# Will this change to a Trainium2 kernel pass its check?

The kernel runs 3 model parts in a row (whispe, codegen350, persimmon) on the 8 cores of one Trainium2 chip. It is written with Tile and Bass and kept as a source tree under src/, which a build step joins into one file. The check builds it, runs it in the instruction-level simulator with the race detector on, and compares the outputs with a reference. The source before the change passes.

## The change

~~~diff
--- a/src/common/ffn.py
+++ b/src/common/ffn.py
@@ -14,8 +14,8 @@
         per = 512 // n
         blocks = h.shape[2]
         for first in range(0, self.hid.shape[1], group):
-            ps = k.banks.f32(self.name, self.bank + first // per, group // per)
-            at = [ps[:, i // per, n * (i % per) : n * (i % per + 1)] for i in range(group)]
+            ps = [k.banks.f32(f"{self.name}{i}", self.bank + first // per + i) for i in range(group // per)]
+            at = [ps[i // per][:, 0, n * (i % per) : n * (i % per + 1)] for i in range(group)]
             for kb in range(blocks):
                 if self.before and first == 0:
                     self.before(kb)
@@ -24,8 +24,8 @@
                         at[i], lhsT=self.w[:, kb, PARTS * m : PARTS * (m + 1)], rhs=h[:, :, kb, :],
                         start=kb == 0 and i % per == 0, stop=kb == blocks - 1, skip_group_check=per > 1,
                     )
-                    if kb == blocks - 1:
-                        self.ready.append((m, at[i]))
+                    if kb == blocks - 1 and i % per == per - 1:
+                        self.ready += [(m - d, at[i - d]) for d in reversed(range(per))]
                     yield
     def step(self, count):
         for _ in range(count):
--- a/src/persimmon/plan.py
+++ b/src/persimmon/plan.py
@@ -9,7 +9,7 @@
 WORK = [
     Buffer("p.z", (64, 1024), BF16, "p.norm", "p.norm"),
     Buffer("p.zl", (128, 8, 32), BF16, "p.norm", "p.up"),
-    Buffer("p.row", (1, 1024), F32, "w.out", "w.out"),
+    Buffer("p.row", (1, 1024), F32, "c.qkv", "c.qkv"),
     Buffer("p.part2", (128, 1024), BF16, "w.up", "c.norm"),
     Buffer("p.relu", (128, 2, 256), F32, "p.up", "p.up"),
     Buffer("p.hid", (128, 8, 256), BF16, "p.up", "p.down"),
--- a/src/schedule.py
+++ b/src/schedule.py
@@ -56,7 +56,8 @@
 def behind_tile(k, j):
     if j:
         w_down.send(k, 0 if j == 1 else j, j + 1)
-        p_fold.weights(k, 3 + j)
+    if j < 3:
+        p_fold.weights(k, 2 + j)
 def nothing():
     pass
 def run(k):
@@ -70,7 +71,7 @@
     c_rotary.tables(k)
     w_out.prepare(k)
     fold = p_fold.Fold(k, 6)
-    fold.step(12)
+    fold.step(4)
     w_out.project(k, w.LEAD, 2)
     fold.step(10)
     w_out.measure(k, w.LEAD)
@@ -79,29 +80,27 @@
     w_out.project(k, w.TRAIL, 0)
     fold.step(10)
     w_out.measure(k, w.TRAIL)
-    fold.turn(4)
-    w_up.start(k, w.LEAD, "e.h0", 4, 2).run()
+    w_up.start(k, w.LEAD, "e.h0", 2, 2).run()
     k.take("p.part2")
     fold_weights(k, range(2))
     w_out.send(k, w.TRAIL, 2, "e.h1", "w.hl1")
     w_out.keep(k, w.TRAIL)
     k.stream.run_behind(p_plan.DOWN_LOADS[:2], k["w.arrived0"])
-    fold_weights(k, range(2, 4))
-    w_down.run(k, LEAD, (2, 4, 6, 2), lambda j: behind_tile(k, j))
-    trail = w_up.start(k, w.TRAIL, "e.h1", 0, 4)
-    trail.run()
+    w_down.run(k, LEAD, (0, 2, 4, 0), lambda j: behind_tile(k, j))
+    w_up.start(k, w.TRAIL, "e.h1", 2, 4).run()
     k.nc.scalar.preload_act_table_set(EXP_SET)
     k.take_rows("w.y", w.MINE)
-    w_hand.total(k, w.LEAD, LEAD, 2)
+    w_hand.total(k, w.LEAD, LEAD, 0)
     c_norm.norm(k)
-    w_down.run(k, TRAIL, (4, 6), lambda j: None)
+    w_down.run(k, TRAIL, (2, 4), lambda j: None)
     c_norm.send(k, 0)
-    fold_weights(k, range(7, 8))
+    fold_weights(k, range(5, 8))
     w_hand.store(k, w.LEAD)
     c_attend.prepare(k)
     k.take_rows("c.y", c.MINE.stop)
-    warm(k, 7, 24)
-    c_qkv.project(k, 4)
+    fold.step(8)
+    warm(k, 5, 14)
+    c_qkv.project(k, 1)
     k.stream.run_behind(p_plan.DOWN_LOADS[2:], k["c.arrived"])
     w_down.send(k, 4, 6, k["c.arrived"])
     w_hand.to_rank0(k, w.LEAD)
@@ -109,6 +108,7 @@
     lead.step(4)
     c_qkv.turns(k, 2, lambda: lead.step(10))
     c_qkv.values(k, 4)
+    fold.turn(5)
     c_attend.maxima(k, 1, lambda: lead.step(4))
     lead.step(32)
     c_attend.weights(k, 1, lambda: trail.step(6))
~~~

## Review

The diff moves banks in src/schedule.py, splits one bank tile in src/common/ffn.py and re-stages p.row. The first question is the order of src/schedule.py, around which every hunk turns: with which bank is Fold made, and how is it stepped?

~~~text
$ cat -n src/schedule.py | sed -n '1,80p'
1	from src.codegen350 import attend as c_attend
2	from src.codegen350 import config as c
3	from src.codegen350 import down as c_down
4	from src.codegen350 import ffn_up as c_up
5	from src.codegen350 import hand_over as c_hand
6	from src.codegen350 import norm_in as c_norm
7	from src.codegen350 import plan as c_plan
8	from src.codegen350 import qkv as c_qkv
9	from src.codegen350 import rotary as c_rotary
10	from src.common import landing
11	from src.common.norms import EXP_SET
12	from src.common.transpose import warm
13	from src.persimmon import down as p_down
14	from src.persimmon import ffn_up as p_up
15	from src.persimmon import finish as p_finish
16	from src.persimmon import fold as p_fold
17	from src.persimmon import norm_in as p_norm
18	from src.persimmon import plan as p_plan
19	from src.whispe import attend as w_attend
20	from src.whispe import config as w
21	from src.whispe import ffn_down as w_down
22	from src.whispe import ffn_up as w_up
23	from src.whispe import hand_over as w_hand
24	from src.whispe import norm_in as w_norm
25	from src.whispe import out_proj as w_out
26	from src.whispe import plan as w_plan
27	from src.whispe import qkv as w_qkv
28	STAGES = (
29	    "start", "w.norm", "w.qkv", "w.values", "w.attend", "w.out", "w.up", "w.down", "w.hand", "c.norm", "w.late", "c.qkv", 
30	    "c.attend", "c.up", "c.down", "w.last", "c.hand", "p.norm", "c.late", "p.up", "p.down", "p.finish", "end",
31	)
32	LEAD, TRAIL = range(4), range(4, 6)
33	C_LEAD, C_TRAIL = range(2, 4), range(2)
34	def shards():
35	    return {**w_plan.SHARDS, **c_plan.SHARDS, **p_plan.SHARDS}
36	def buffers(tables):
37	    weights = [*w_plan.WEIGHTS, *c_plan.WEIGHTS, *p_plan.WEIGHTS]
38	    return [*tables, *landing.BUFFERS, *weights, *w_plan.WORK, *c_plan.WORK, *p_plan.WORK]
39	def load(k):
40	    group = []
41	    w_norm.load(k)
42	    for one in (w_qkv.load, w_out.load, w_hand.load, c_norm.load, c_hand.load, p_finish.load):
43	        one(k, group)
44	    k.nc.scalar.preload_act_table_set(EXP_SET)
45	    k.stream.run(w_plan.LOADS)
46	    k.stream.small(k.nc.sync, group)
47	    k.stream.run(c_plan.LOADS)
48	    for one in (w_up.load, c_up.load, p_up.load):
49	        one(k)
50	    w_attend.prepare(k)
51	    k.take_rows("w.xl", w.MINE)
52	    k.consts.late()
53	def fold_weights(k, blocks):
54	    for fb in blocks:
55	        p_fold.weights(k, fb)
56	def behind_tile(k, j):
57	    if j:
58	        w_down.send(k, 0 if j == 1 else j, j + 1)
59	        p_fold.weights(k, 3 + j)
60	def nothing():
61	    pass
62	def run(k):
63	    w_norm.run(k, w_qkv.Projections(k).step)
64	    k.stream.run(p_plan.UP_LOADS)
65	    k.local_rows(k["w.xl"], k.ins["whispe_x"], w.TILES)
66	    c_rotary.load(k)
67	    p_norm.load(k)
68	    w_attend.run(k)
69	    k.consts.selectors()
70	    c_rotary.tables(k)
71	    w_out.prepare(k)
72	    fold = p_fold.Fold(k, 6)
73	    fold.step(12)
74	    w_out.project(k, w.LEAD, 2)
75	    fold.step(10)
76	    w_out.measure(k, w.LEAD)
77	    w_out.send(k, w.LEAD, 4, "e.h0", "w.hl0")
78	    w_out.keep(k, w.LEAD)
79	    w_out.project(k, w.TRAIL, 0)
80	    fold.step(10)
~~~

Lines 72 to 80 show Fold made with bank 6 and stepped 12, 10 and 10 in the old source; the lines after 80 are not yet shown. What follows to the end of run, and which calls name banks between the new fold.step(8) and fold.turn(5)?

~~~text
$ cat -n src/schedule.py | sed -n '80,150p'
80	    fold.step(10)
81	    w_out.measure(k, w.TRAIL)
82	    fold.turn(4)
83	    w_up.start(k, w.LEAD, "e.h0", 4, 2).run()
84	    k.take("p.part2")
85	    fold_weights(k, range(2))
86	    w_out.send(k, w.TRAIL, 2, "e.h1", "w.hl1")
87	    w_out.keep(k, w.TRAIL)
88	    k.stream.run_behind(p_plan.DOWN_LOADS[:2], k["w.arrived0"])
89	    fold_weights(k, range(2, 4))
90	    w_down.run(k, LEAD, (2, 4, 6, 2), lambda j: behind_tile(k, j))
91	    trail = w_up.start(k, w.TRAIL, "e.h1", 0, 4)
92	    trail.run()
93	    k.nc.scalar.preload_act_table_set(EXP_SET)
94	    k.take_rows("w.y", w.MINE)
95	    w_hand.total(k, w.LEAD, LEAD, 2)
96	    c_norm.norm(k)
97	    w_down.run(k, TRAIL, (4, 6), lambda j: None)
98	    c_norm.send(k, 0)
99	    fold_weights(k, range(7, 8))
100	    w_hand.store(k, w.LEAD)
101	    c_attend.prepare(k)
102	    k.take_rows("c.y", c.MINE.stop)
103	    warm(k, 7, 24)
104	    c_qkv.project(k, 4)
105	    k.stream.run_behind(p_plan.DOWN_LOADS[2:], k["c.arrived"])
106	    w_down.send(k, 4, 6, k["c.arrived"])
107	    w_hand.to_rank0(k, w.LEAD)
108	    lead, trail = c_up.start(k, c.LEAD, 0), c_up.start(k, c.TRAIL, 2)
109	    lead.step(4)
110	    c_qkv.turns(k, 2, lambda: lead.step(10))
111	    c_qkv.values(k, 4)
112	    c_attend.maxima(k, 1, lambda: lead.step(4))
113	    lead.step(32)
114	    c_attend.weights(k, 1, lambda: trail.step(6))
115	    c_attend.values(k, 1)
116	    trail.step(32)
117	    lead.store()
118	    trail.store()
119	    k.nc.scalar.preload_act_table_set(EXP_SET)
120	    c_attend.maxima(k, 0, nothing)
121	    c_down.run(k, 2, 0)
122	    c_attend.weights(k, 0, nothing)
123	    c_down.run(k, 3, 2)
124	    c_attend.values(k, 0)
125	    w_hand.total(k, w.TRAIL, TRAIL, 0)
126	    w_hand.store(k, w.TRAIL)
127	    c_down.run(k, 0, 4)
128	    w_hand.to_rank0(k, w.TRAIL)
129	    c_hand.total(k, c.LEAD, C_LEAD, 0)
130	    p_norm.norm(k)
131	    c_down.run(k, 1, 2)
132	    p_norm.send(k, 4)
133	    c_hand.store(k, c.LEAD)
134	    c_hand.to_rank0(k, c.LEAD)
135	    p_up.run(k)
136	    c_hand.total(k, c.TRAIL, C_TRAIL, 6)
137	    c_hand.store(k, c.TRAIL)
138	    c_hand.to_rank0(k, c.TRAIL)
139	    w_hand.to_output(k, w.LEAD, LEAD, k["p.arrived"])
140	    w_hand.to_output(k, w.TRAIL, TRAIL, k["p.arrived"])
141	    c_hand.to_output(k, c.LEAD, C_LEAD, k["p.arrived"])
142	    c_hand.to_output(k, c.TRAIL, C_TRAIL)
143	    p_down.run(k)
144	    p_finish.run(k)
~~~

Lines 84 to 143 give the order: after warm and c_qkv.project comes c_up, and its steps surround the new fold.turn(5). The import at line 16 leads to src/persimmon/fold.py. Which banks and which SBUF tiles does Fold touch in step, turn and weights, and what must be done before turn?

~~~text
$ cat -n src/persimmon/fold.py | sed -n '1,80p'
1	from src.common.types import ALU, F32, PARTS
2	BLOCKS, HALVES = 8, 2
3	def block(k, half, fb):
4	    return k[f"p.wup{2 * half + fb // 4}"][:, fb % 4, :]
5	class Fold:
6	    def __init__(self, k, bank):
7	        self.k, self.row = k, k.banks.pair("p_row", bank)
8	        self.products = self._products()
9	    def _products(self):
10	        k, last = self.k, HALVES * BLOCKS - 1
11	        for i in range(last + 1):
12	            half, fb = divmod(i, BLOCKS)
13	            for n, ps in enumerate(self.row):
14	                k.nc.tensor.matmul(
15	                    ps[:1, 0, :], lhsT=k["p.bm"][:, half, fb : fb + 1], rhs=block(k, half, fb)[:, 512 * n : 512 * (n + 1)],
16	                    start=i == 0, stop=i == last,
17	                )
18	                yield
19	    def step(self, count):
20	        for _ in range(count):
21	            next(self.products, None)
22	    def turn(self, bank):
23	        k, nc, row = self.k, self.k.nc, self.k.take("p.row")
24	        for n, ps in enumerate(self.row):
25	            nc.scalar.copy(out=row[:, 512 * n : 512 * (n + 1)], in_=ps[:1, 0, :])
26	        ps = k.banks.f32("p_column", bank)
27	        for m in range(BLOCKS):
28	            nc.tensor.matmul(
29	                ps[:, 0, m : m + 1], lhsT=row[:, PARTS * m : PARTS * (m + 1)], rhs=k.consts.one[:], start=True, stop=True
30	            )
31	        k.live["p.bias"] = k.small.tile([PARTS, BLOCKS], F32, name="p_bias", bufs=1)
32	        nc.vector.tensor_tensor(out=k["p.bias"][:], in0=ps[:, 0, :BLOCKS], in1=k["p.bup"][:], op=ALU.add)
33	def weights(k, fb):
34	    one, two, part = block(k, 0, fb), block(k, 1, fb), k["p.part2"]
35	    gains = [k["p.gm"][:, half, fb : fb + 1] for half in range(HALVES)]
36	    k.nc.vector.tensor_scalar(out=part[:], in0=two, scalar1=gains[1], scalar2=None, op0=ALU.mult)
37	    k.nc.vector.scalar_tensor_tensor(out=one, in0=one, scalar=gains[0], in1=part[:], op0=ALU.mult, op1=ALU.add)
~~~

In fold.py lines 11 to 17 the 32 products run half 0 first, so 4+10+10=24 cover half 0 and blocks 0 to 3 of half 1; line 36 only reads half 1 and line 37 overwrites half 0, so the delayed eight still read raw half 1. Open hazards: lifetimes of p.wup, p.bm and p.row, banks 6 and 7 held long, and shared banks elsewhere. How long does src/persimmon/plan.py keep those tiles?

~~~text
$ cat -n src/persimmon/plan.py | sed -n '1,60p'
1	from src.common.arena import Buffer
2	from src.common.stream import Load, whole
3	from src.common.types import AXES, BF16, F32
4	SHARDS = {"persimmon_w_up": (None, AXES), "persimmon_b_up": (AXES,), "persimmon_w_down": (AXES, None)}
5	WEIGHTS = [
6	    *(Buffer(f"p.wup{i}", (128, 4, 1024), BF16, "w.qkv", "p.up") for i in range(4)),
7	    *(Buffer(f"p.wdn{i}", (128, 2, 2048), BF16, ("w.up", "c.qkv")[i // 2], "p.down") for i in range(4)),
8	]
9	WORK = [
10	    Buffer("p.z", (64, 1024), BF16, "p.norm", "p.norm"),
11	    Buffer("p.zl", (128, 8, 32), BF16, "p.norm", "p.up"),
12	    Buffer("p.row", (1, 1024), F32, "w.out", "w.out"),
13	    Buffer("p.part2", (128, 1024), BF16, "w.up", "c.norm"),
14	    Buffer("p.relu", (128, 2, 256), F32, "p.up", "p.up"),
15	    Buffer("p.hid", (128, 8, 256), BF16, "p.up", "p.down"),
16	    Buffer("p.part", (128, 2, 2048), BF16, "p.down", "p.finish"),
17	    Buffer("p.y", (64, 2048), BF16, "p.finish", "p.finish"),
18	]
19	def _up(i):
20	    half, first = i // 2, 4 * (i % 2)
21	    def source(ins):
22	        rows = ins["persimmon_w_up"].rearrange("(h p k) n -> h p k n", h=2, k=8)
23	        return rows[half][:, first : first + 4, :]
24	    return Load(f"p.wup{i}", whole, source)
25	def _down(i):
26	    return Load(f"p.wdn{i}", whole, lambda ins: ins["persimmon_w_down"].rearrange("(m p) n -> p m n", p=128)[:, 2 * i : 2 * i + 2, :])
27	UP_LOADS = [_up(i) for i in range(4)]
28	DOWN_LOADS = [_down(i) for i in range(4)]
~~~

plan.py lines 6 to 13 keep p.wup0 to p.wup3 from w.qkv to p.up, which closes their lifetime; p.bm is not listed there, and p.row is taken in Fold.turn (fold.py line 23). Which Buffer entries name the c. stages, and which lines define or call banks and take?

~~~text
$ grep -rnE 'Buffer\(.*"(w\.late|c\.norm|c\.qkv|c\.attend|c\.up|w\.hand|w\.down|w\.up|w\.last|c\.down)"|def (take|take_rows|f32|pair|place|warm|scratch|bf16)|banks\.|warm\(' src
src/schedule.py:103:    warm(k, 7, 24)
src/common/transpose.py:8:        ps = k.banks.f32(name, bank + half)
src/common/transpose.py:15:def warm(k, bank, count):
src/common/transpose.py:16:    ps = k.banks.f32("warm", bank)
src/common/kit.py:15:    def take(self, name):
src/common/kit.py:18:    def take_rows(self, name, used):
src/common/arena.py:40:    def take(self, name):
src/common/banks.py:7:    def f32(self, name, bank, count=1, parts=PARTS):
src/common/banks.py:10:    def pair(self, name, bank):
src/common/banks.py:12:    def bf16(self, name, bank, shape):
src/common/attention.py:23:        ps = k.banks.f32(f"{self.tag}_s", self._next("s"), self.wide)
src/common/attention.py:35:        ps = k.banks.f32(f"{self.tag}_row", self.banks["row"])
src/common/attention.py:44:        ps = k.banks.f32(f"{self.tag}_st", self._next("st"))
src/common/attention.py:63:        ps = k.banks.f32(f"{self.tag}_av", self.banks["av"])
src/common/ffn.py:17:            ps = k.banks.f32(self.name, self.bank + first // per, group // per)
src/common/ffn.py:44:        ps, at = k.banks.f32(name, bank + n), slice(512 * n, 512 * (n + 1))
src/whispe/norm_in.py:28:    ps = k.banks.f32("w_turn", 4 + fb % 4)
src/whispe/norm_in.py:42:    warm(k, 0, 42)
src/whispe/hand_over.py:8:    k.live[f"w.total{rows.start}"] = pair = k.banks.pair("w_sum", bank)
src/whispe/plan.py:14:    Buffer("w.wup", (128, 8, 512), BF16, "start", "w.late"),
src/whispe/plan.py:15:    Buffer("w.wdn", (128, 4, 1024), BF16, "start", "w.late"),
src/whispe/plan.py:27:    Buffer("w.hi", (128, 1024), BF16, "w.out", "w.last"),
src/whispe/plan.py:28:    Buffer("w.lo", (128, 1024), BF16, "w.out", "w.last"),
src/whispe/plan.py:30:    Buffer("w.hl0", (128, 8, 64), BF16, "w.out", "w.late"),
src/whispe/plan.py:31:    Buffer("w.hl1", (128, 8, 32), BF16, "w.out", "w.late"),
src/whispe/plan.py:32:    Buffer("w.hid", (128, 4, 768), BF16, "w.up", "w.late"),
src/whispe/plan.py:33:    Buffer("w.part", (128, 6, 1024), BF16, "w.down", "w.late"),
src/whispe/plan.py:34:    Buffer("w.y", (128, 1024), BF16, "w.hand", "c.late"),
src/whispe/out_proj.py:17:    k.live[f"w.sum{rows.start}"] = pair = k.banks.pair("w_out", bank)
src/whispe/qkv.py:15:                self.ps[x] = k.banks.f32(f"w_{x}", half + 2 * i)
src/whispe/qkv.py:30:    ps = k.banks.f32("w_v", bank)
src/persimmon/ffn_up.py:12:        ps = [k.banks.f32("p_up", first // 2 + i) for i in range(2)]
src/persimmon/plan.py:7:    *(Buffer(f"p.wdn{i}", (128, 2, 2048), BF16, ("w.up", "c.qkv")[i // 2], "p.down") for i in range(4)),
src/persimmon/plan.py:13:    Buffer("p.part2", (128, 1024), BF16, "w.up", "c.norm"),
src/persimmon/fold.py:7:        self.k, self.row = k, k.banks.pair("p_row", bank)
src/persimmon/fold.py:26:        ps = k.banks.f32("p_column", bank)
src/persimmon/finish.py:10:        cols, pair = slice(1024 * half, 1024 * (half + 1)), k.banks.pair("p_sum", 4 + 2 * half)
src/build.py:181:    def place(name):
src/codegen350/hand_over.py:8:    k.live[f"c.total{rows.start}"] = pair = k.banks.pair("c_sum", bank)
src/codegen350/plan.py:10:    Buffer("c.wq", (128, 8, 128), BF16, "start", "c.qkv"),
(60 lines in all)
~~~

The grep put p.part2 at w.up to c.norm and showed w_sum as a pair kept in k.live at whispe/hand_over.py line 8. The diff moves w_hand.total(LEAD) from bank 2 to 0, while c_norm.send takes bank 0 before w_hand.store. Who reads that pair, and does store still need it after c_norm.send?

~~~text
$ cat -n src/whispe/hand_over.py | sed -n '1,50p'
1	from src.common.finish import collect, copy_rows, reduce_rows
2	from src.common.finish import store as store_rows
3	from src.common.landing import partial
4	from src.common.params import row
5	def load(k, group):
6	    row(k, "w.bdn", k.ins["whispe_b_down"], group)
7	def total(k, rows, tiles, bank):
8	    k.live[f"w.total{rows.start}"] = pair = k.banks.pair("w_sum", bank)
9	    parts = [(j, partial(k, "e.got", 1024 * j, 1024)) for j in tiles]
10	    reduce_rows(k, pair, parts, rows, "w.bdn", (k["w.hi"], k["w.lo"]))
11	def store(k, rows):
12	    copy_rows(k, k["w.y"], k[f"w.total{rows.start}"], rows)
13	def to_rank0(k, rows):
14	    collect(k, k[f"e.w{rows.start}"], k["w.y"][rows, :])
15	def to_output(k, rows, tiles, after=None):
16	    store_rows(k, k[f"e.w{rows.start}"], k.outs[0], tiles.start, len(tiles), after)
~~~

The pair made in total is still read by copy_rows in store (hand_over.py line 12), and store at schedule.py line 100 runs after c_norm.send(k, 0) at line 98. Now total also takes bank 0. What banks does c_norm.send use, and what does c_norm.norm read?

~~~text
$ cat -n src/codegen350/norm_in.py | sed -n '1,40p'
1	from src.codegen350.config import MINE
2	from src.common.landing import hidden
3	from src.common.norms import RowNorm
4	from src.common.params import columns
5	from src.common.transpose import BLOCKS, turn_rows
6	def load(k, group):
7	    columns(k, "c.ga", k.ins["codegen350_g_a"], BLOCKS, group)
8	    columns(k, "c.ba", k.ins["codegen350_b_a"], BLOCKS, group)
9	def norm(k):
10	    RowNorm(k, k["w.total0"], MINE).write(k.take("c.z"))
11	def send(k, bank):
12	    own, to = k.take("c.hl"), hidden(k, "e.h0", 64)
13	    turn_rows(k, "c_turn", bank, own, k["c.z"], MINE, lambda half: k.exchange.gather_blocks(to, own[:], half))
~~~

The grep showed bank + half at line 8 of src/common/transpose.py and warm at line 15. Whether two banks from the number given to send are used decides whether bank 1 is reused under w_sum. Which banks do turning and warm take?

~~~text
$ cat -n src/common/transpose.py | sed -n '1,25p'
1	BLOCKS = 8
2	def turn(k, out, z, rows, block):
3	    src = z[rows, :].rearrange("t (p k) -> t k p", k=BLOCKS)[:, block, :]
4	    k.nc.tensor.matmul(out, lhsT=src, rhs=k.consts.ident[rows, rows], start=True, stop=True)
5	def turn_rows(k, name, bank, out, z, rows, send=None):
6	    n = rows.stop - rows.start
7	    for half in range(2):
8	        ps = k.banks.f32(name, bank + half)
9	        for i in range(BLOCKS // 2):
10	            turn(k, ps[:, 0, n * i : n * (i + 1)], z, rows, BLOCKS // 2 * half + i)
11	        at = slice(BLOCKS // 2 * half, BLOCKS // 2 * (half + 1))
12	        k.nc.vector.tensor_copy(out=out[:, at, :], in_=ps[:, 0, : n * BLOCKS // 2].rearrange("p (b t) -> p b t", t=n))
13	        if send:
14	            send(half)
15	def warm(k, bank, count):
16	    ps = k.banks.f32("warm", bank)
17	    for _ in range(count):
18	        k.nc.tensor.matmul(ps[:, 0, :], lhsT=k.consts.ones[:, :128], rhs=k.consts.ones[:], start=True, stop=True)
~~~

transpose.py line 8 takes banks 0 and 1 for c_turn, and norm_in.py lines 10 to 13 write c.z from w.total0 before send. w_sum in banks 0 and 1 is still read by the later w_hand.store. What does taking a bank do to a tile that is still live there: does it ask for a wait?

~~~text
$ cat -n src/common/banks.py | sed -n '1,30p'
1	from src.common.types import BF16, F32, PARTS
2	BANK = 2048
3	WIDE = 512
4	class Banks:
5	    def __init__(self, pool):
6	        self.pool = pool
7	    def f32(self, name, bank, count=1, parts=PARTS):
8	        assert 0 <= bank and bank + count <= 8
9	        return self.pool.tile([parts, count, WIDE], F32, offset=bank * BANK, name=name)
10	    def pair(self, name, bank):
11	        return [self.f32(f"{name}{n}", bank + n) for n in range(2)]
12	    def bf16(self, name, bank, shape):
13	        return self.pool.tile(list(shape), BF16, offset=bank * BANK, name=name)
~~~

banks.py line 9 places each tile by offset in a pool and asks no wait itself, so the pool decides what the covered w_sum means to a later reader. Which library lines speak of tiles placed at an offset, of overlap and of release?

~~~text
$ grep -rnE 'overlap|offset: ?(int|Optional)|stale|already released|use after' lib/concourse/tile.py
(library or docs, not printed)
~~~

The hits in lib/concourse/tile.py did not show what a covered tile means to a later reader. Which library lines define the pool class and state how its tile at an offset is released?

~~~text
$ grep -rnE 'Banks\(|Arena\(|[Mm]anual_?[Pp]ool|tile_pool\(|class .*Pool|def tile\(.*offset|overlapping (tile|alloc|region)|released.*(read|tile|access)|implicit.*release' lib/concourse
(library or docs, not printed)
~~~

The grep pointed to lib/concourse/tile_rust.pyi with TilePool at lines 77 to 176. Those lines should say how a tile at an offset waits for a covered tile; this decides the class of failure at c_turn. Does the next tile wait for the last read of the earlier one, although that read comes later in program order?

~~~text
$ cat -n lib/concourse/tile_rust.pyi | sed -n '77,156p'
(library or docs, not printed)
~~~

The lines read in tile_rust.pyi listed the pool's signatures and did not state the release rule, so that rule stays open, as does the engine of copy_rows. What is settled is that w_sum and c_turn both claim banks 0 and 1 while w_sum has a later reader. How does the check on the changed kernel end?

## Verdict

1. The change delays eight fold products and p.row, and moves w_down, w_up and warm off banks 6 and 7, where p_row now stays until turn(5); w_hand.total(LEAD) moves from bank 2 to bank 0.
2. Fold data: fold.py 11-17 runs half 0 first. 4+10+10=24 products cover half 0 and blocks 0-3 of half 1. The delayed eight read half 1, which line 37 does not write. plan.py line 6 keeps p.wup until p.up. The folded blocks are 0-1, then 2-4, then 5-7, so each once.
3. Before, w_hand.total(LEAD) held w_sum in banks 2 and 3, c_norm.send took 0 and 1, and w_down.run(TRAIL) had 4 and 6.
4. Now total takes banks 0 and 1 (hand_over.py line 8, banks.py lines 10-11). c_norm.send(k, 0) puts c_turn in banks 0 and 1 (norm_in.py line 13, transpose.py line 8) at schedule.py line 98. w_hand.store reads w_sum at line 100 (hand_over.py line 12). norm only reads it earlier, so it does not end the tile.
5. This weighs most. c_turn likely waits for the release of w_sum, hence for the copy in store, which likely stands behind the c_turn copy on VectorE (transpose.py line 12): a cycle. The engine of copy_rows and the pool's release rule were not read.
6. Open: the bytes shared with p.row in c.qkv, the split tiles of ffn.py, the bank users between project and turn(5), the lifetime of p.bm. The heaviest risk likely fires as a deadlock.

Forecast: deadlock.

## The check

~~~text
tile_stack_whispe_codegen350_persimmon.py: 42 modules, 1300 lines
E   concourse.bass_interp.DeadlockException: Deadlock detected!
E   Tile c_turn_1155 (needed by I-1156, InstMatmult from src/common/transpose.py:4) is waiting for a slot of tag 'offset=0 bytes=2048 bufs=1 align_bytes=32' of pool 'banks' (bufs=1); all of that tag's slots are held by w_sum0_1101.
E   If the tiles on a line above must be live at the same time, raise bufs= for their tag or give some of them another tag.
E   If tiles on the same bytes must be live at the same time, give one of them other bytes, for example with offset= or a larger ring window.
Core 0 deadlocked waiting for tile slot c_turn_1155 (space=PSUM, bytes=262144, tag=Some("offset=0 bytes=2048 bufs=1 align_bytes=32_banks_101")) in I-1156
(cores stuck: [0]; every core's waits and its program are in check.log)
1 failed
~~~

## Finding the cause

The message names w_sum0 holding the bytes at offset 0 that c_turn needs, as the verdict weighed. One possible cure gives c_turn or w_sum other banks. schedule.py calls w_down.run(TRAIL) between them with banks 2 and 4: does src/whispe/ffn_down.py copy each pair out at once, so that c_turn may follow in banks 2 and 3?

~~~text
$ cat -n src/whispe/ffn_down.py | sed -n '1,40p'
1	from src.common.ffn import down_tile
2	from src.common.finish import send_partial
3	def run(k, tiles, banks, then):
4	    if "w.part" not in k.live:
5	        k.take("w.part")
6	    pairs = [(k["w.hid"][:, m, :], k["w.wdn"][:, m, :]) for m in range(4)]
7	    for n, j in enumerate(tiles):
8	        down_tile(k, "w_down", banks[n % len(banks)], pairs, j, k["w.part"][:, j, :])
9	        then(j)
10	def send(k, lo, hi, after=None):
11	    part = k["w.part"][:, lo:hi, :].rearrange("p a b -> p (a b)")
12	    send_partial(k, k["e.got"][:, 1024 * lo : 1024 * hi], part, after)
~~~

That also depends on the helper at src/common/ffn.py line 44, which takes bank + n in the down product; the changed up step stands at lines 14 to 30. Which engine copies a down pair out, and when?

~~~text
$ cat -n src/common/ffn.py | sed -n '1,60p'
1	from src.common.types import ALU, PARTS, SLICE
2	def scale_block(k, h, kb, gain, bias):
3	    at = h[:, :, kb, :]
4	    return k.nc.vector.tensor_scalar(
5	        out=at, in0=at, scalar1=gain[:, kb : kb + 1], scalar2=bias[:, kb : kb + 1], op0=ALU.mult, op1=ALU.add
6	    )
7	class Up:
8	    def __init__(self, k, name, h, w, hid, bank, group, emit, before=None):
9	        self.k, self.name, self.h, self.w, self.hid = k, name, h, w, hid
10	        self.bank, self.group, self.emit, self.before = bank, group, emit, before
11	        self.ready, self.products = [], self._products()
12	    def _products(self):
13	        k, h, n, group = self.k, self.h, 8 * self.h.shape[3], self.group
14	        per = 512 // n
15	        blocks = h.shape[2]
16	        for first in range(0, self.hid.shape[1], group):
17	            ps = [k.banks.f32(f"{self.name}{i}", self.bank + first // per + i) for i in range(group // per)]
18	            at = [ps[i // per][:, 0, n * (i % per) : n * (i % per + 1)] for i in range(group)]
19	            for kb in range(blocks):
20	                if self.before and first == 0:
21	                    self.before(kb)
22	                for i, m in enumerate(range(first, first + group)):
23	                    k.nc.tensor.matmul(
24	                        at[i], lhsT=self.w[:, kb, PARTS * m : PARTS * (m + 1)], rhs=h[:, :, kb, :],
25	                        start=kb == 0 and i % per == 0, stop=kb == blocks - 1, skip_group_check=per > 1,
26	                    )
27	                    if kb == blocks - 1 and i % per == per - 1:
28	                        self.ready += [(m - d, at[i - d]) for d in reversed(range(per))]
29	                    yield
30	    def step(self, count):
31	        for _ in range(count):
32	            next(self.products, None)
33	    def store(self):
34	        split = "p (s j t) -> p s j t"
35	        while self.ready:
36	            m, pre = self.ready.pop(0)
37	            self.emit(m, self.hid[:, m, :].rearrange("p (j s t) -> p s j t", s=8, t=SLICE), pre.rearrange(split, s=8, t=SLICE))
38	    def run(self):
39	        for _ in self.products:
40	            self.store()
41	        self.store()
42	def down_tile(k, name, bank, pairs, j, out):
43	    for n in range(out.shape[1] // 512):
44	        ps, at = k.banks.f32(name, bank + n), slice(512 * n, 512 * (n + 1))
45	        for i, (left, right) in enumerate(pairs):
46	            k.nc.tensor.matmul(
47	                ps[:, 0, :], lhsT=left[:, PARTS * j : PARTS * (j + 1)], rhs=right[:, at], start=i == 0, stop=i == len(pairs) - 1
48	            )
49	        if n % 2:
50	            k.nc.scalar.copy(out=out[:, at], in_=ps[:, 0, :])
51	        else:
52	            k.nc.vector.tensor_copy(out=out[:, at], in_=ps[:, 0, :])
~~~

The diff also moves c_qkv.project to bank 1, while c_up lead is started with bank 0 and warm runs in bank 5. Which banks does src/codegen350/qkv.py take, and until which call are they held?

~~~text
$ cat -n src/codegen350/qkv.py | sed -n '1,60p'
1	from src.codegen350.config import TILES
2	from src.codegen350.rotary import turn
3	from src.common.ffn import scale_block
4	from src.common.landing import hidden
5	from src.common.types import PARTS, SLICE
6	def project(k, bank):
7	    nc, h, raw = k.nc, hidden(k, "e.h0", 64), k.take("c.raw")
8	    k.take("c.turn")
9	    ps = [k.banks.f32(f"c_{x}", bank + i) for i, x in enumerate("qkv")]
10	    for kb in range(8):
11	        k.live["c.arrived"] = scale_block(k, h, kb, k["c.ga"], k["c.ba"])
12	        for i, x in enumerate("qkv"):
13	            nc.tensor.matmul(ps[i][:, 0, :], lhsT=k[f"c.w{x}"][:, kb, :], rhs=h[:, :, kb, :], start=kb == 0, stop=kb == 7)
14	    for i, x in enumerate("qkv"):
15	        own = raw[:, i, :].rearrange("p (j s t) -> p s j t", s=8, t=SLICE)
16	        got = ps[i][:, 0, :].rearrange("p (s j t) -> p s j t", s=8, t=SLICE)
17	        if x == "k":
18	            nc.vector.tensor_copy(out=own, in_=got)
19	        else:
20	            nc.scalar.copy(out=own, in_=got)
21	def turns(k, bank, between):
22	    raw, scratch = k["c.raw"], k["c.turn"]
23	    for i, x in enumerate("qk"):
24	        turn(k, raw[:, i, :], (scratch[:, 2 * i, :], scratch[:, 2 * i + 1, :]), k[f"c.{x}"], bank + i)
25	        between()
26	def values(k, bank):
27	    nc, vt, v = k.nc, k.banks.bf16("c_vt", bank, [PARTS, TILES, PARTS]), k["c.v"]
28	    for j in range(TILES):
29	        nc.tensor.transpose(vt[:, j, :], k["c.raw"][:, 2, PARTS * j : PARTS * (j + 1)], k.consts.ident[:])
30	    nc.scalar.copy(out=v[:, 0, :, :64], in_=vt[:, :, :64])
31	    nc.scalar.copy(out=v[:, 1, :, 64:], in_=vt[:, :, 64:])
~~~

ffn.py lines 49 to 52 copy each down bank out directly after its products, so w_down of TRAIL does not hold banks 2 and 3 past its own calls. qkv.py lines 9 to 20 likewise empty banks 1 to 3 within project. Does c_norm.send in banks 2 and 3 remove the wait?

The message names c_turn (src/common/transpose.py line 4) waiting for the slot at offset 0, held by w_sum0. The change moved w_hand.total(LEAD) from bank 2 to bank 0 in schedule.py, but left c_norm.send(k, 0). total keeps w_sum in banks 0 and 1 for w_hand.store, whose copy_rows reads it (src/whispe/hand_over.py lines 8 and 12). turn_rows takes banks 0 and 1 (transpose.py line 8) before that store. Its products therefore wait for a read that is issued later. Banks 6 and 7 stay with p_row until fold.turn(5). Banks 2 and 3 are free for c_turn: the first TRAIL tile of w_down uses them and copies them out directly (src/common/ffn.py lines 44 to 52), before c_norm.send.

~~~diff
--- a/src/schedule.py
+++ b/src/schedule.py
@@ -93,7 +93,7 @@
     w_hand.total(k, w.LEAD, LEAD, 0)
     c_norm.norm(k)
     w_down.run(k, TRAIL, (2, 4), lambda j: None)
-    c_norm.send(k, 0)
+    c_norm.send(k, 2)
     fold_weights(k, range(5, 8))
     w_hand.store(k, w.LEAD)
     c_attend.prepare(k)
~~~

The build likely gets past c_turn, since banks 2 and 3 wait only for the copies of the first TRAIL tile. The check likely passes; what stays unread includes the bytes of p.row in stage c.qkv and the banks of the attention calls.

~~~text
tile_stack_whispe_codegen350_persimmon.py: 42 modules, 1300 lines
Relative error of output 0 in the simulator: 3.464e-03
Relative error of output 1 in the simulator: 4.918e-03
Relative error of output 2 in the simulator: 5.756e-03
1 passed
~~~

## Why

The change moved w_hand.total(k, w.LEAD, LEAD, ...) in src/schedule.py from bank 2 to bank 0, so w_sum0 and w_sum1 lie in banks 0 and 1, and w_hand.store passes them to copy_rows (src/whispe/hand_over.py lines 8 and 12). Before that store stands c_norm.send(k, 0), whose turn_rows puts c_turn in banks 0 and 1 (src/common/transpose.py line 8). The build stopped in a deadlock: c_turn waited for the slot at offset 0, held by w_sum0. With c_norm.send(k, 2) as the only further edit the check passed, which bears out the shared banks as the cause; the message itself names only offset 0. In the source before the change and in the version that passed, c_turn had other banks than the w_sum pair that store was still to read; where they coincided, the build deadlocked.

Read before the verdict: src/schedule.py:1-80, src/schedule.py:80-150, src/persimmon/fold.py:1-80, src/persimmon/plan.py:1-60, src/whispe/hand_over.py:1-50, src/codegen350/norm_in.py:1-40, src/common/transpose.py:1-25, src/common/banks.py:1-30, lib/concourse/tile_rust.pyi:77-156.
